# Will this change to a Trainium2 kernel pass its check?

The kernel runs 3 model parts in a row (pythia1b, helium, granmoe) on the 8 cores of one Trainium2 chip. It is written with Tile and Bass and kept as a source tree under src/, which a build step joins into one file. The check builds it, runs it in the instruction-level simulator with the race detector on, and compares the outputs with a reference. The source before the change passes.

## The change

~~~diff
--- a/src/granmoe/body.py
+++ b/src/granmoe/body.py
@@ -7,15 +7,14 @@
 from src.pythia1b import finish as p_finish
 from src.pythia1b import second
 FILL = 2
-def decode(k, lane_1, meanwhile):
+def decode(k, lane_1):
     k.act.preload_act_table_set("natural_log_exp_and_others")
     late, lane_0 = second.down_late(k, (0, 1, 2, 3)), h_finish.fold_on_dve(k, 0)
     values = prepare.sort_values(k)
     squared = project.inputs(k, 6)
     take(lane_1)
     h_body.send_lane(k, 1)
-    meanwhile(k)
-    project.root(k, 7, squared)
+    project.root(k, 4, squared)
     projected = project.products(k, 5)
     take(late, FILL)
     project.keep(k, 5, projected)
@@ -27,13 +26,13 @@
     take(values)
     take(lane_0)
     folded = h_finish.fold(k, 1, 0)
-    attend.sums(k, (6, 7), powers)
+    attend.sums(k, (6, 5), powers)
     halves = [(slice(96 * n, 96 * n + 96), k.a[f"rows_h{n}"][:, :OWN]) for n in range(2)]
     k.pieces_h = to_rows(k, k.a["own_h"], halves, 2, ("act", "dve"), folded, k.folded_h)
-    mixed = attend.mix(k, 5)
+    mixed = attend.mix(k, 1)
     k.part_z = attend.output(k, 4, mixed)
     finish.residual(k, 6)
 def late_rows(k):
-    p_finish.open_late(k, (5, 7))
-    k.pieces_late = p_finish.rows_late(k, (5, 7))
+    p_finish.open_late(k, (5, 0))
+    k.pieces_late = p_finish.rows_late(k, (5, 0))
 
--- a/src/helium/body.py
+++ b/src/helium/body.py
@@ -1,10 +1,12 @@
 from src.common import exchange
 from src.common.exchange import arrival, sent
 from src.common.fold import to_rows
-from src.common.shapes import EARLY
+from src.common.shapes import EARLY, OWN
 from src.helium import down, gate_up, norm
 from src.pythia1b import finish
 DOWN_BANKS = (0, 1, 2, 3)
+EARLY_BANK = 7
+LAST_BANK = 7
 def squares(k, lane):
     norm.squares(k, lane, sent(k, "part_b0"), sent(k, "part_b1"))
 def inputs(k):
@@ -15,7 +17,9 @@
 def gate_and_up(k):
     k.joined, k.gated = [None] * 7, [None] * 7
     k.act.preload_act_table_set("natural_log_exp_and_others")
+    opened = finish.residual(k, "early", EARLY_BANK)
     filled = gate_up.together(k, (0, 1, 2))
+    folded_early = finish.fold_early(k, EARLY_BANK, opened)
     norm.root(k, 1)
     k.act.preload_act_table_set("silu_and_others")
     gate_up.scale(k, 0, filled)
@@ -23,19 +27,21 @@
     for f in range(4):
         gate_up.join(k, f)
         gate_up.scale(k, f + 2, filled if f == 0 else gate_up.single(k, f + 2))
+        if f == 1:
+            early_rows(k, folded_early)
     gate_up.join(k, 4)
     gate_up.join(k, 5)
     gate_up.scale(k, 6, gate_up.single(k, 6))
     gate_up.join(k, 6)
     k.gate_up_done = k.now("pe")
+def early_rows(k, folded):
+    (k.piece_early,) = to_rows(k, k.a["own_early"], [(slice(0, EARLY), k.a["rows_early"][:, :OWN])], EARLY_BANK, ("act",), folded)
 def down_first(k):
     for d in range(3):
         down.product(k, d, DOWN_BANKS[d], range(6))
-    opened = finish.residual(k, "early", 4)
     for d in range(8):
-        bank = DOWN_BANKS[d % 4]
+        bank = LAST_BANK if d == 7 else DOWN_BANKS[d % 4]
         down.keep_part(k, d, bank, down.product(k, d, bank, range(6, 7) if d < 3 else range(7)), "act")
-    k.folded_early = finish.fold_early(k, 4, opened)
 def down_lane(k, lane):
     for n, d in enumerate(range(8 + lane, 16, 2)):
         bank = DOWN_BANKS[n % 4]
@@ -44,6 +50,4 @@
 def send_lane(k, lane):
     send = exchange.lane_of(k.a["send_h"], lane)
     exchange.scatter(k, f"part_h{lane}", send, k.a[f"recv_h{lane}"], k.now("act"), k.now("dve"), arrival(k, "gated"))
-def early_rows(k):
-    (k.piece_early,) = to_rows(k, k.a["own_early"], [(slice(0, EARLY), k.a["piece_early"])], 5, ("act",), k.folded_early)
 
--- a/src/pythia1b/plan.py
+++ b/src/pythia1b/plan.py
@@ -29,16 +29,15 @@
     ("recv_y0", "act", 6144, (P, 8, HALF), BF16, "down_b", "gate_up"),
     ("recv_y1", "act", 9216, (P, 8, HALF), BF16, "down_b", "gate_up"),
     ("send_early", "w1", 56832, (P, TILES, EARLY), BF16, "down_b", "hdown"),
-    ("recv_early", "act", 16896, (P, 8, 2 * EARLY), BF16, "down_b", "hdown"),
+    ("recv_early", "act", 16896, (P, 8, 2 * EARLY), BF16, "down_b", "gate_up"),
     ("send_late", "w1", 26624, (P, TILES, LATE), BF16, "hdown", "decode"),
     ("recv_late", "w1", 42496, (P, 8, 2 * LATE), BF16, "hdown", "decode"),
     ("own_b", "const", 4096, (P, 2, HALF), BF16, "down_b", "decode"),
-    ("own_early", "const", 4864, (P, 2, EARLY), BF16, "hdown", "decode"),
+    ("own_early", "const", 4864, (P, 2, EARLY), BF16, "gate_up", "gate_up"),
     ("fold_tmp", "act", 12288, (P, 2, 2 * EARLY), F32, "down_b", "decode"),
     ("piece_b", "act", 67712, (96, 2, OWN), BF16, "down_a", "hdown"),
-    ("piece_early", "w1", 37376, (P, OWN), BF16, "hdown", "decode"),
     ("rows_b", "act", 36864, (96, 2, 2048), BF16, "down_a", "gate_up"),
-    ("rows_early", "w1", 28672, (P, 2048), BF16, "hdown", "final"),
+    ("rows_early", "act", 45056, (P, 2048), BF16, "gate_up", "gate_up"),
     ("rows_late", "w1", 32768, (LATE, 2048), BF16, "hdown", "final"),
     ("gains", "const", 0, (P, 88), F32, "front", "final"),
     ("rows_8", "const", 4096, (9, 1024), BF16, "front", "front"),
--- a/src/schedule.py
+++ b/src/schedule.py
@@ -20,18 +20,18 @@
         layer_two(k)
         finish_first(k, section)
         store.rows_landed(k, section, "rows_b")
+        store.rows_landed(k, section, "rows_early")
     store.prompt_b(k)
+    store.prompt_early(k)
     with k.open("second") as section:
         forget_first(k)
         end_of_layer_two(k)
         layer_three(k)
-        store.rows_landed(k, section, "rows_early")
         section.finish("rows_h0", k.pieces_h[0])
         section.finish("rows_h1", k.pieces_h[1])
         section.finish("g_part recv_z", k.part_z)
         section.finish("g_rows", k.residual_kept)
         section.finish("rows_late", *k.pieces_late)
-    store.prompt_early(k)
     stored(k, "rows_h0", store.helium_0)
     stored(k, "rows_h1", store.helium_1)
     stored(k, "rows_late", store.prompt_late)
@@ -51,7 +51,6 @@
     section.finish("hid_a", k.hid_ready[0, 7])
     section.finish("mix_t", k.mixed)
     section.finish("own_b", k.folded_b)
-    section.finish("own_early", k.folded_early)
     section.finish("f_q f_k f_v", k.weights_folded)
     section.finish("keys_t", k.keys_repeated)
     section.finish("recv_y0 recv_y1", k.h_in_ready[1, 7])
@@ -64,7 +63,7 @@
     section.finish_loads("g_wo")
 def forget_first(k):
     k.hid_ready, k.joined = {key: None for key in k.hid_ready}, [None] * 7
-    k.mixed = k.folded_early = k.keys_repeated = k.cleared = k.kept = None
+    k.mixed = k.keys_repeated = k.cleared = k.kept = None
 def stored(k, rows, out):
     with k.open(rows) as section:
         store.rows_landed(k, section, rows)
@@ -103,22 +102,19 @@
     h_body.inputs(k)
     exchange.signal(k, "read", k.kept, *k.squared, k.h_in_ready[1, 7])
     h_body.gate_and_up(k)
+    exchange.to_root(k, [from_first_columns(k, "rows_early", k.piece_early, arrival(k, "y1"))])
     exchange.signal(k, "gated", k.gate_up_done)
     prepare.clear_parts(k)
     h_body.down_first(k)
     exchange.gather(k, "x", k.a["send_x"], k.a["recv_x"], k.shared, arrival(k, "read"))
 def end_of_layer_two(k):
-    k.stream.feed(g_load.past(k, "v_past", "v_stage"))
+    k.stream.feed(g_load.past(k, "v_past", "v_stage"), sent(k, "rows_early"))
     take(h_body.down_lane(k, 0))
     h_body.send_lane(k, 0)
-    h_body.early_rows(k)
-def early_rows_to_root(k):
-    early = exchange.Job("rows_early", [row_transfer(k.a["piece_early"], k.a["rows_early"])], (k.piece_early, arrival(k, "gated")))
-    exchange.to_root(k, [early])
 def layer_three(k):
     lane_1 = h_body.down_lane(k, 1)
     take(lane_1, 2)
-    g_body.decode(k, lane_1, early_rows_to_root)
+    g_body.decode(k, lane_1)
     second.send_late(k, k.late_parts, arrival(k, "gated"))
     g_body.late_rows(k)
     z = exchange.Job("z", [(lambda rank: k.a["recv_z"][:, rank, :], k.a["g_part"])], (k.part_z,), from_root=False)
~~~

## Review

The diff moves rows_early to a new pool offset and lifetime, and gives its banks, send and store new places. Which lines of src/ name rows_early, own_early, piece_early, recv_early, fold_early or from_first_columns, and so place, write or read these tiles before the change?

~~~text
$ grep -rnE 'rows_early|own_early|piece_early|recv_early|fold_early|folded_early|from_first_columns|prompt_early|row_transfer|rows_landed' src
src/schedule.py:2:from src.common.exchange import arrival, row_transfer, sent
src/schedule.py:22:        store.rows_landed(k, section, "rows_b")
src/schedule.py:28:        store.rows_landed(k, section, "rows_early")
src/schedule.py:34:    store.prompt_early(k)
src/schedule.py:54:    section.finish("own_early", k.folded_early)
src/schedule.py:67:    k.mixed = k.folded_early = k.keys_repeated = k.cleared = k.kept = None
src/schedule.py:70:        store.rows_landed(k, section, rows)
src/schedule.py:92:    second.down_early(k, range(0, 16, 2))
src/schedule.py:94:    halves = [row_transfer(k.a["piece_b"][:, n, :], k.a["rows_b"][:, n]) for n in range(2)]
src/schedule.py:116:    early = exchange.Job("rows_early", [row_transfer(k.a["piece_early"], k.a["rows_early"])], (k.piece_early, arrival(k, "gated")))
src/schedule.py:125:    rows = [from_first_columns(k, f"rows_h{n}", k.pieces_h[n]) for n in range(2)]
src/schedule.py:126:    exchange.to_root(k, [*rows, z, from_first_columns(k, "rows_late", *k.pieces_late)])
src/schedule.py:127:def from_first_columns(k, rows, *ready):
src/schedule.py:128:    return exchange.Job(rows, [row_transfer(k.a[rows][:, :OWN], k.a[rows])], ready, from_root=False)
src/common/exchange.py:68:def row_transfer(piece, rows):
src/common/store.py:4:def rows_landed(k, section, rows, *more):
src/common/store.py:12:def prompt_early(k):
src/common/store.py:13:    _rows(k, k.outs[0][:EARLY, :], k.a["rows_early"])
src/pythia1b/plan.py:32:    ("recv_early", "act", 16896, (P, 8, 2 * EARLY), BF16, "down_b", "hdown"),
src/pythia1b/plan.py:36:    ("own_early", "const", 4864, (P, 2, EARLY), BF16, "hdown", "decode"),
src/pythia1b/plan.py:39:    ("piece_early", "w1", 37376, (P, OWN), BF16, "hdown", "decode"),
src/pythia1b/plan.py:41:    ("rows_early", "w1", 28672, (P, 2048), BF16, "hdown", "final"),
src/pythia1b/finish.py:32:def fold_early(k, bank, opened):
src/pythia1b/finish.py:34:    take(sum_parts(k, k.a["recv_early"]))
src/pythia1b/second.py:39:def down_early(k, tiles):
src/pythia1b/second.py:43:    exchange.scatter(k, "part_early", both_lanes(k.a["send_early"]), k.a["recv_early"], k.now("act"), arrival(k, "y1"))
src/helium/body.py:38:    k.folded_early = finish.fold_early(k, 4, opened)
src/helium/body.py:48:    (k.piece_early,) = to_rows(k, k.a["own_early"], [(slice(0, EARLY), k.a["piece_early"])], 5, ("act",), k.folded_early)
~~~

The grep listed, among other places, schedule.py lines 22 to 34 and 127, exchange.py 68, store.py 4 to 13, plan.py 32 to 41, finish.py 32, second.py 43. What order do the sections and stores have in schedule.py?

~~~text
$ cat -n src/schedule.py | sed -n '1,80p'
1	from src.common import consts, exchange, store, vectors
2	from src.common.exchange import arrival, row_transfer, sent
3	from src.common.kit import take
4	from src.common.shapes import OWN
5	from src.granmoe import body as g_body
6	from src.granmoe import finish as g_finish
7	from src.granmoe import load as g_load
8	from src.granmoe import prepare
9	from src.granmoe import project
10	from src.helium import body as h_body
11	from src.helium import load as h_load
12	from src.pythia1b import load, norm, prompt, second
13	def run(k):
14	    with k.open("constants", ends=("pool",)):
15	        consts.emit(k)
16	        norm.constants(k)
17	        prepare.constants(k)
18	    with k.open("first") as section:
19	        layer_one(k)
20	        layer_two(k)
21	        finish_first(k, section)
22	        store.rows_landed(k, section, "rows_b")
23	    store.prompt_b(k)
24	    with k.open("second") as section:
25	        forget_first(k)
26	        end_of_layer_two(k)
27	        layer_three(k)
28	        store.rows_landed(k, section, "rows_early")
29	        section.finish("rows_h0", k.pieces_h[0])
30	        section.finish("rows_h1", k.pieces_h[1])
31	        section.finish("g_part recv_z", k.part_z)
32	        section.finish("g_rows", k.residual_kept)
33	        section.finish("rows_late", *k.pieces_late)
34	    store.prompt_early(k)
35	    stored(k, "rows_h0", store.helium_0)
36	    stored(k, "rows_h1", store.helium_1)
37	    stored(k, "rows_late", store.prompt_late)
38	    with k.open("final"):
39	        g_finish.fold(k, 1)
40	        exchange.all_sent(k)
41	    store.decoded(k)
42	def finish_first(k, section):
43	    section.finish("hid_b", k.keys_read)
44	    section.finish("h_hid h_root", k.joined[6])
45	    section.finish("h_down w_o w_down", k.now("pe"))
46	    for bank in k.banks[:4]:
47	        section.finish(f"bank{bank.number}", *bank.free)
48	    section.finish("x w_v w_q w_k h_a h_m w_up", k.up_done)
49	    section.finish("w_gate h_up_lo h_up_hi h_in0 h_in1 recv_b0 recv_b1", k.gate_up_done)
50	    section.finish("k_past", k.keys_read)
51	    section.finish("hid_a", k.hid_ready[0, 7])
52	    section.finish("mix_t", k.mixed)
53	    section.finish("own_b", k.folded_b)
54	    section.finish("own_early", k.folded_early)
55	    section.finish("f_q f_k f_v", k.weights_folded)
56	    section.finish("keys_t", k.keys_repeated)
57	    section.finish("recv_y0 recv_y1", k.h_in_ready[1, 7])
58	    section.finish("y_last", k.kept)
59	    section.finish("send_h recv_x", k.now("act"))
60	    section.finish("recv_z", k.parts_cleared)
61	    section.finish("g_x g_mix", k.cleared)
62	    section.finish("x_own", k.small["rest"].now())
63	    section.finish("rows_2", k.small["biases"].now())
64	    section.finish_loads("g_wo")
65	def forget_first(k):
66	    k.hid_ready, k.joined = {key: None for key in k.hid_ready}, [None] * 7
67	    k.mixed = k.folded_early = k.keys_repeated = k.cleared = k.kept = None
68	def stored(k, rows, out):
69	    with k.open(rows) as section:
70	        store.rows_landed(k, section, rows)
71	    out(k)
72	def layer_one(k):
73	    for sp_half, act_half in zip(load.prompt(k, 0), load.prompt(k, 1)):
74	        k.stream.load(k.sp, *sp_half)
75	        k.stream.load(k.act, *act_half)
76	    vectors.load_gains(k)
77	    vectors.load_small(k)
78	    k.stream.feed(load.projections(k) + load.up(k) + load.out(k))
79	    vectors.load_own(k)
80	    k.stream.feed(g_load.projections(k) + g_load.past(k, "k_past", "k_past"))
~~~

Lines 18 to 64 showed the section order and the finish calls, own_early's at line 54 among them, but the listing stopped at line 80, so from_first_columns was not shown. What do lines 81 to 128, named by the first grep, show of the order of sends, feeds and layers around the moved early rows?

~~~text
$ cat -n src/schedule.py | sed -n '81,129p'
81	    prompt.projections(k, prompt.front(k))
82	    k.stream.feed(h_load.gate(k) + h_load.up_low(k), k.k_filled)
83	    prompt.attention_and_up(k)
84	    k.hold(k.pool, k.softmax_done)
85	    project.clear(k)
86	    second.up_first_half(k)
87	    k.stream.feed(h_load.up_high(k), k.up_done)
88	    second.down_second_half(k)
89	    second.turn_keys(k)
90	    k.folded_b = [second.gather_half_b(k, lane) for lane in range(2)][-1]
91	    prepare.repeat_keys(k)
92	    second.down_early(k, range(0, 16, 2))
93	    second.turn_half_b(k, second.RESIDUAL_BANK)
94	    halves = [row_transfer(k.a["piece_b"][:, n, :], k.a["rows_b"][:, n]) for n in range(2)]
95	    exchange.to_root(k, [exchange.Job("rows_b", halves, (*k.pieces_b, arrival(k, "y1")))])
96	    second.send_early(k)
97	    k.stream.feed(h_load.down(k) + g_load.output(k), arrival(k, "y1"), sent(k, "y1"), sent(k, "rows_b"))
98	    project.keep_residual(k)
99	    prepare.load_library(k)
100	    h_body.squares(k, 0)
101	    h_body.squares(k, 1)
102	def layer_two(k):
103	    h_body.inputs(k)
104	    exchange.signal(k, "read", k.kept, *k.squared, k.h_in_ready[1, 7])
105	    h_body.gate_and_up(k)
106	    exchange.signal(k, "gated", k.gate_up_done)
107	    prepare.clear_parts(k)
108	    h_body.down_first(k)
109	    exchange.gather(k, "x", k.a["send_x"], k.a["recv_x"], k.shared, arrival(k, "read"))
110	def end_of_layer_two(k):
111	    k.stream.feed(g_load.past(k, "v_past", "v_stage"))
112	    take(h_body.down_lane(k, 0))
113	    h_body.send_lane(k, 0)
114	    h_body.early_rows(k)
115	def early_rows_to_root(k):
116	    early = exchange.Job("rows_early", [row_transfer(k.a["piece_early"], k.a["rows_early"])], (k.piece_early, arrival(k, "gated")))
117	    exchange.to_root(k, [early])
118	def layer_three(k):
119	    lane_1 = h_body.down_lane(k, 1)
120	    take(lane_1, 2)
121	    g_body.decode(k, lane_1, early_rows_to_root)
122	    second.send_late(k, k.late_parts, arrival(k, "gated"))
123	    g_body.late_rows(k)
124	    z = exchange.Job("z", [(lambda rank: k.a["recv_z"][:, rank, :], k.a["g_part"])], (k.part_z,), from_root=False)
125	    rows = [from_first_columns(k, f"rows_h{n}", k.pieces_h[n]) for n in range(2)]
126	    exchange.to_root(k, [*rows, z, from_first_columns(k, "rows_late", *k.pieces_late)])
127	def from_first_columns(k, rows, *ready):
128	    return exchange.Job(rows, [row_transfer(k.a[rows][:, :OWN], k.a[rows])], ready, from_root=False)
~~~

The first grep pointed to row_transfer at exchange.py line 68, and the diff calls to_root and sent on rows_early. Which semaphores, waits and queues do Job, to_root, scatter, signal, sent and arrival use, and how is a count shared between transfers?

~~~text
$ cat -n src/common/exchange.py | sed -n '1,80p'
1	from typing import NamedTuple
2	from concourse.libnrt import PhysicalAddress
3	from concourse.replica_groups import get_dma_mask_from_physical, logical_to_physical_core_id
4	from src.common.order import Mark
5	from src.common.shapes import CORES, OWN
6	NODE_CORES, ALL_ENGINES = 128, 16
7	class Port:
8	    def __init__(self, k, name):
9	        self.arrived, self.sent = (k.tc.alloc_semaphore(f"{kind}_{name}") for kind in ("arrived", "sent"))
10	        self.total, self.own = 0, k.pool.remote_dma_broadcast_local_sem_inc
11	def _open(k, name, after):
12	    port = k.ports[name] = Port(k, name)
13	    k.hold(k.pool, *after)
14	    return port
15	def _send(k, name, out, in_, after, **pattern):
16	    port = _open(k, name, after)
17	    inst = k.pool.remote_dma_broadcast_einops(out, in_, port.arrived, port.sent, **pattern)
18	    port.total = inst.ins.remote_sem_inc()
19	class Job(NamedTuple):
20	    name: str
21	    transfers: list
22	    after: tuple
23	    from_root: bool = True
24	def to_root(k, jobs):
25	    ports = [Port(k, job.name) for job in jobs]
26	    for port, job in zip(ports, jobs):
27	        senders = range(0 if job.from_root else 1, CORES)
28	        port.total, port.own = sum(_engines(r) for r in senders) * len(job.transfers), ALL_ENGINES * len(job.transfers)
29	        k.ports[job.name] = port
30	    for arm in k.pool.switch_core_id(n=NODE_CORES):
31	        rank = arm.logical % CORES
32	        root = PhysicalAddress.from_phys(logical_to_physical_core_id(arm.logical - rank))
33	        mask = get_dma_mask_from_physical(arm.pa.phys, root.phys)
34	        assert mask.bit_count() == _engines(rank)
35	        for port, job in zip(ports, jobs):
36	            for mark in job.after:
37	                k.pool.wait_ge(mark.sem, mark.value)
38	            sent = 0
39	            if rank or job.from_root:
40	                for to, source in job.transfers:
41	                    k.pool.remote_dma(to(rank), source, port.arrived, port.sent, root.pnc, root.rid, mask)
42	                    sent += _engines(rank)
43	            if rank:
44	                k.pool.sem_inc(port.arrived, port.total)
45	            if sent < port.own:
46	                k.pool.sem_inc(port.sent, port.own - sent)
47	def all_sent(k):
48	    for name in k.ports:
49	        k.hold(k.pool, sent(k, name))
50	def _engines(rank):
51	    return ALL_ENGINES if rank < CORES // 2 else 8
52	def arrival(k, name):
53	    return Mark(k.ports[name].arrived, k.ports[name].total, None)
54	def sent(k, name):
55	    return Mark(k.ports[name].sent, k.ports[name].own, None)
56	def signal(k, name, *after):
57	    port = _open(k, name, after)
58	    inst = k.pool.remote_sem_update_broadcast(port.arrived, port.sent)
59	    port.total = inst.ins.remote_sem_inc()
60	def scatter(k, name, send, recv, *after):
61	    _send(k, name, recv, send, after, rearrange="R p S t -> S p R t")
62	def lane_of(ap, lane):
63	    return ap.rearrange("p (i j) t -> p j i t", j=2)[:, lane]
64	def both_lanes(ap):
65	    return ap.rearrange("p (i j) t -> p i (j t)", j=2)
66	def gather(k, name, mine, every, *after):
67	    _send(k, name, every, mine, after, repeat="R p f -> S p R f")
68	def row_transfer(piece, rows):
69	    return lambda rank: rows[:, rank * OWN : (rank + 1) * OWN], piece
~~~

The schedule lines showed that line 111 feeds v_past and passes no mark before the change. Exchange lines 36 to 46 showed that rank 0 with from_root False waits for the job's marks, sends no row, and then bumps port.sent. What lies at act 45056 to 49152 in plan.py and during which phases?

~~~text
$ cat -n src/pythia1b/plan.py | sed -n '1,80p'
1	from src.common.arena import BF16, F32
2	from src.common.shapes import EARLY, HALF, LATE, OWN, P, T, TILES
3	BUFFERS = [
4	    ("x", "w1", 0, (P, 3, 2048), BF16, "front", "front"),
5	    ("w_v", "w1", 12288, (P, 2, 2048), BF16, "front", "qk"),
6	    ("w_q", "w1", 20480, (P, 2, 2048), BF16, "front", "qk"),
7	    ("w_k", "w1", 28672, (P, 2, 2048), BF16, "front", "qk"),
8	    ("h_a", "w1", 36864, (P, TILES, T), BF16, "front", "qk"),
9	    ("h_m", "w1", 49280, (P, TILES, T), BF16, "front", "up"),
10	    ("w_up", "w2", 0, (P, 2, 8192), BF16, "front", "up"),
11	    ("w_o", "w3", 0, (P, 2, 2048), BF16, "front", "decode"),
12	    ("w_down", "w3", 8192, (P, 8, 2048), BF16, "front", "decode"),
13	    ("hid_b", "act", 0, (P, 8, HALF), BF16, "attend", "down_b"),
14	    ("hid_a", "act", 3072, (P, 8, HALF), BF16, "up", "decode"),
15	    ("q_t", "act", 6144, (P, 2, T), BF16, "qk", "attend"),
16	    ("k_t", "act", 7680, (P, 2, T), BF16, "qk", "attend"),
17	    ("trig_raw", "act", 9216, (32, 2, T // 32, 32), BF16, "front", "qk"),
18	    ("junk", "act", 12288, (P, 2048), BF16, "front", "front"),
19	    ("v_r", "act", 13824, (P, 3, OWN), BF16, "qk", "attend"),
20	    ("probs", "act", 11520, (P, 3, T), BF16, "attend", "attend"),
21	    ("probs_t", "act", 9216, (P, 3, T), BF16, "attend", "attend"),
22	    ("mix_t", "act", 15360, (P, 2, T), BF16, "attend", "decode"),
23	    ("rope_tab", "act", 16896, (64, 2, T), BF16, "front", "attend"),
24	    ("rope_tmp", "act", 18432, (64, 2, T), F32, "attend", "attend"),
25	    ("x_own", "act", 66176, (P, 3, OWN), BF16, "front", "decode"),
26	    ("send_b", "act", 21504, (P, TILES, HALF), BF16, "down_b", "down_a"),
27	    ("recv_b0", "act", 27648, (P, 8, HALF), BF16, "front", "down_a"),
28	    ("recv_b1", "act", 30720, (P, 8, HALF), BF16, "front", "down_a"),
29	    ("recv_y0", "act", 6144, (P, 8, HALF), BF16, "down_b", "gate_up"),
30	    ("recv_y1", "act", 9216, (P, 8, HALF), BF16, "down_b", "gate_up"),
31	    ("send_early", "w1", 56832, (P, TILES, EARLY), BF16, "down_b", "hdown"),
32	    ("recv_early", "act", 16896, (P, 8, 2 * EARLY), BF16, "down_b", "hdown"),
33	    ("send_late", "w1", 26624, (P, TILES, LATE), BF16, "hdown", "decode"),
34	    ("recv_late", "w1", 42496, (P, 8, 2 * LATE), BF16, "hdown", "decode"),
35	    ("own_b", "const", 4096, (P, 2, HALF), BF16, "down_b", "decode"),
36	    ("own_early", "const", 4864, (P, 2, EARLY), BF16, "hdown", "decode"),
37	    ("fold_tmp", "act", 12288, (P, 2, 2 * EARLY), F32, "down_b", "decode"),
38	    ("piece_b", "act", 67712, (96, 2, OWN), BF16, "down_a", "hdown"),
39	    ("piece_early", "w1", 37376, (P, OWN), BF16, "hdown", "decode"),
40	    ("rows_b", "act", 36864, (96, 2, 2048), BF16, "down_a", "gate_up"),
41	    ("rows_early", "w1", 28672, (P, 2048), BF16, "hdown", "final"),
42	    ("rows_late", "w1", 32768, (LATE, 2048), BF16, "hdown", "final"),
43	    ("gains", "const", 0, (P, 88), F32, "front", "final"),
44	    ("rows_8", "const", 4096, (9, 1024), BF16, "front", "front"),
45	    ("rows_1", "const", 352, (4, P), BF16, "front", "front"),
46	    ("rows_2", "act", 68736, (15, OWN), BF16, "front", "decode"),
47	    ("pick_biases", "act", 69248, (3, P), BF16, "front", "decode"),
48	    ("bias", "const", 928, (P, 20), F32, "front", "final"),
49	    ("stats", "const", 1024, (P, 3, 24), F32, "front", "front"),
50	    ("moments", "const", 1312, (P, 3, 2), F32, "front", "front"),
51	    ("norm_scale", "const", 1344, (P, 3), F32, "front", "front"),
52	    ("act_sums", "const", 1376, (P, 4), F32, "front", "front"),
53	    ("row_max", "const", 1408, (P, 3, 2), F32, "front", "down_a"),
54	    ("row_sum", "const", 1440, (P, 3, 2), F32, "front", "down_a"),
55	]
56	GAIN_A, BIAS_A, GAIN_M, BIAS_M, GAIN_H, GAIN_G = 0, 16, 32, 48, 64, 80
57	B_Q, B_K, B_V, B_O, B_DOWN, B_UP, B_OUT = 0, 2, 4, 6, 8, 10, 18
~~~

Plan lines 29 to 41 place rows_b at act 36864 with 8192 bytes, so it ends at 45056, where the moved rows_early begins; the other plan files were not shown. Which other buffers of src/ lie in act or const, at which offsets and phases, and could they share 45056 to 49152 with rows_early?

~~~text
$ grep -rnE '\("[a-z_0-9]+", "(act|const)", [0-9]+|^ *PHASES|"gate_up", "hdown"|hdown.*decode.*final' src
src/common/arena.py:6:PHASES = ("front", "qk", "attend", "up", "down_b", "down_a", "gate_up", "hdown", "decode", "final")
src/common/consts.py:9:    ("ident", "const", 1856, (P, P), BF16, "front", "final"),
src/common/consts.py:10:    ("ones", "const", 2112, (P, P), BF16, "front", "final"),
src/common/consts.py:11:    ("causal", "const", 2368, (P, P), BF16, "front", "final"),
src/common/consts.py:12:    ("turn", "const", 2624, (64, 64), BF16, "front", "final"),
src/common/consts.py:13:    ("eps", "const", 2752, (P, 1), F32, "front", "final"),
src/common/consts.py:14:    ("eps_ln", "const", 2784, (P, 1), F32, "front", "final"),
src/pythia1b/plan.py:13:    ("hid_b", "act", 0, (P, 8, HALF), BF16, "attend", "down_b"),
src/pythia1b/plan.py:14:    ("hid_a", "act", 3072, (P, 8, HALF), BF16, "up", "decode"),
src/pythia1b/plan.py:15:    ("q_t", "act", 6144, (P, 2, T), BF16, "qk", "attend"),
src/pythia1b/plan.py:16:    ("k_t", "act", 7680, (P, 2, T), BF16, "qk", "attend"),
src/pythia1b/plan.py:17:    ("trig_raw", "act", 9216, (32, 2, T // 32, 32), BF16, "front", "qk"),
src/pythia1b/plan.py:18:    ("junk", "act", 12288, (P, 2048), BF16, "front", "front"),
src/pythia1b/plan.py:19:    ("v_r", "act", 13824, (P, 3, OWN), BF16, "qk", "attend"),
src/pythia1b/plan.py:20:    ("probs", "act", 11520, (P, 3, T), BF16, "attend", "attend"),
src/pythia1b/plan.py:21:    ("probs_t", "act", 9216, (P, 3, T), BF16, "attend", "attend"),
src/pythia1b/plan.py:22:    ("mix_t", "act", 15360, (P, 2, T), BF16, "attend", "decode"),
src/pythia1b/plan.py:23:    ("rope_tab", "act", 16896, (64, 2, T), BF16, "front", "attend"),
src/pythia1b/plan.py:24:    ("rope_tmp", "act", 18432, (64, 2, T), F32, "attend", "attend"),
src/pythia1b/plan.py:25:    ("x_own", "act", 66176, (P, 3, OWN), BF16, "front", "decode"),
src/pythia1b/plan.py:26:    ("send_b", "act", 21504, (P, TILES, HALF), BF16, "down_b", "down_a"),
src/pythia1b/plan.py:27:    ("recv_b0", "act", 27648, (P, 8, HALF), BF16, "front", "down_a"),
src/pythia1b/plan.py:28:    ("recv_b1", "act", 30720, (P, 8, HALF), BF16, "front", "down_a"),
src/pythia1b/plan.py:29:    ("recv_y0", "act", 6144, (P, 8, HALF), BF16, "down_b", "gate_up"),
src/pythia1b/plan.py:30:    ("recv_y1", "act", 9216, (P, 8, HALF), BF16, "down_b", "gate_up"),
src/pythia1b/plan.py:32:    ("recv_early", "act", 16896, (P, 8, 2 * EARLY), BF16, "down_b", "hdown"),
src/pythia1b/plan.py:35:    ("own_b", "const", 4096, (P, 2, HALF), BF16, "down_b", "decode"),
src/pythia1b/plan.py:36:    ("own_early", "const", 4864, (P, 2, EARLY), BF16, "hdown", "decode"),
src/pythia1b/plan.py:37:    ("fold_tmp", "act", 12288, (P, 2, 2 * EARLY), F32, "down_b", "decode"),
src/pythia1b/plan.py:38:    ("piece_b", "act", 67712, (96, 2, OWN), BF16, "down_a", "hdown"),
src/pythia1b/plan.py:40:    ("rows_b", "act", 36864, (96, 2, 2048), BF16, "down_a", "gate_up"),
src/pythia1b/plan.py:43:    ("gains", "const", 0, (P, 88), F32, "front", "final"),
src/pythia1b/plan.py:44:    ("rows_8", "const", 4096, (9, 1024), BF16, "front", "front"),
src/pythia1b/plan.py:45:    ("rows_1", "const", 352, (4, P), BF16, "front", "front"),
src/pythia1b/plan.py:46:    ("rows_2", "act", 68736, (15, OWN), BF16, "front", "decode"),
src/pythia1b/plan.py:47:    ("pick_biases", "act", 69248, (3, P), BF16, "front", "decode"),
src/pythia1b/plan.py:48:    ("bias", "const", 928, (P, 20), F32, "front", "final"),
src/pythia1b/plan.py:49:    ("stats", "const", 1024, (P, 3, 24), F32, "front", "front"),
src/pythia1b/plan.py:50:    ("moments", "const", 1312, (P, 3, 2), F32, "front", "front"),
src/pythia1b/plan.py:51:    ("norm_scale", "const", 1344, (P, 3), F32, "front", "front"),
(73 lines in all)
~~~

The grep showed 40 of 73 lines, so the plan lines of helium and granmoe stay open. Hazards named: bytes of rows_early at 45056, root's own columns lacking a wait before the store, v_past overwriting rows, banks 7, 4 and 5, own_early. In store.py lines 4 to 13, which marks and which ranks guard the store?

~~~text
$ cat -n src/common/store.py | sed -n '1,45p'
1	from src.common.exchange import arrival
2	from src.common.shapes import EARLY, HALF
3	from src.granmoe.config import PADDED, SEQS
4	def rows_landed(k, section, rows, *more):
5	    k.hold(k.sp, arrival(k, rows), *more)
6	    k.sp.clobber_nop([k.sp.lower_ap(k.a[rows])])
7	    section.finish(rows, k.done("sp", k.sp.nop()))
8	def _rows(k, out, rows):
9	    k.sp.dma_start(out=out, in_=rows, cond=k.is_root)
10	def prompt_b(k):
11	    _rows(k, k.outs[0][HALF:, :].rearrange("(n p) d -> p n d", p=96), k.a["rows_b"])
12	def prompt_early(k):
13	    _rows(k, k.outs[0][:EARLY, :], k.a["rows_early"])
14	def prompt_late(k):
15	    _rows(k, k.outs[0][EARLY:HALF, :], k.a["rows_late"])
16	def helium_0(k):
17	    _rows(k, k.outs[1][:96, :], k.a["rows_h0"])
18	def helium_1(k):
19	    _rows(k, k.outs[1][96:, :], k.a["rows_h1"])
20	def decoded(k):
21	    for i in range(4):
22	        (k.act, k.sp)[i % 2].dma_start(out=k.outs[2][:, 256 * i : 256 * i + 256], in_=k.a["g_out"][PADDED * i : PADDED * i + SEQS, :])
~~~

Store line 5 holds sp on arrival and on any marks passed in *more, and schedule line 22's new sibling passes no piece mark; exchange lines 27 to 28 leave rank 0 out of that total. Whether the section orders root's own write is open. Where are open, finish, hold and done defined, and which buffers sit at act 36000 to 49999?

~~~text
$ grep -rnE 'def (open|finish|finish_loads|hold|done|now|feed|to_rows|single)\(|^class |"act", (3[6-9]|4[0-9])[0-9]{3},|"const", 4[0-9]{3}|v_stage' src
src/schedule.py:111:    k.stream.feed(g_load.past(k, "v_past", "v_stage"))
src/common/kit.py:7:class Kit:
src/common/kit.py:20:    def open(self, name, ends=("pe", "act", "dve")):
src/common/kit.py:22:    def hold(self, engine, *marks):
src/common/kit.py:24:    def done(self, engine, inst):
src/common/kit.py:30:    def now(self, engine):
src/common/arena.py:10:class Buffer:
src/common/arena.py:20:class Arena:
src/common/stream.py:3:class Stream:
src/common/stream.py:16:    def feed(self, loads, *after):
src/common/order.py:3:class Mark(NamedTuple):
src/common/order.py:7:class Count:
src/common/order.py:14:    def now(self):
src/common/order.py:16:class Bank:
src/common/order.py:19:class Past(dict):
src/common/order.py:22:class Section:
src/common/order.py:25:    def finish(self, names, *marks):
src/common/order.py:28:    def finish_loads(self, names):
src/common/order.py:69:def hold(k, engine, marks):
src/common/fold.py:16:def to_rows(k, own, pieces, bank, engines, *ready):
src/common/exchange.py:7:class Port:
src/common/exchange.py:19:class Job(NamedTuple):
src/pythia1b/plan.py:35:    ("own_b", "const", 4096, (P, 2, HALF), BF16, "down_b", "decode"),
src/pythia1b/plan.py:36:    ("own_early", "const", 4864, (P, 2, EARLY), BF16, "hdown", "decode"),
src/pythia1b/plan.py:40:    ("rows_b", "act", 36864, (96, 2, 2048), BF16, "down_a", "gate_up"),
src/pythia1b/plan.py:44:    ("rows_8", "const", 4096, (9, 1024), BF16, "front", "front"),
src/granmoe/plan.py:6:    ("k_past", "act", 36864, (ROWS, SEQS, LANES * HEAD), BF16, "front", "down_b"),
src/granmoe/plan.py:7:    ("v_stage", "act", 36864, (ROWS, SEQS, LANES * HEAD), BF16, "hdown", "decode"),
src/granmoe/plan.py:9:    ("g_wq", "act", 49152, (P, TILES, 2 * HEAD), BF16, "front", "up"),
src/granmoe/plan.py:14:    ("keys_t", "act", 49152, (P, PAIRS, COLUMNS), BF16, "down_b", "decode"),
src/granmoe/prepare.py:45:        k.hold(k.dve, k.loaded["v_stage"])
src/granmoe/prepare.py:46:        source = k.a["v_stage"].rearrange("p b (l e) -> p l b e", l=LANES)[:, lane]
src/build.py:43:class Module:
src/helium/gate_up.py:27:def single(k, f):
~~~

The grep pointed to order.py lines 22 to 69 for Section and hold, and showed k_past (front to down_b) and v_stage (hdown to decode) at act 36864, neither of them in phase gate_up. Do Section.finish and the section's end order the root's own ACT write before the sp store?

~~~text
$ cat -n src/common/order.py | sed -n '1,80p'
1	from typing import NamedTuple
2	ENGINES = ("pe", "act", "dve", "pool", "sp")
3	class Mark(NamedTuple):
4	    sem: object
5	    value: int
6	    section: str | None
7	class Count:
8	    def __init__(self, k, name, step=1):
9	        self.k, self.sem, self.step, self.value = k, k.tc.alloc_semaphore(name), step, 0
10	    def mark(self, inst):
11	        inst.then_inc(self.sem, self.step)
12	        self.value += self.step
13	        return self.now()
14	    def now(self):
15	        return Mark(self.sem, self.value, self.k.section.name)
16	class Bank:
17	    def __init__(self, number):
18	        self.number, self.free = number, ()
19	class Past(dict):
20	    def __missing__(self, name):
21	        return None
22	class Section:
23	    def __init__(self, k, name, ends):
24	        self.k, self.name, self.ends, self.finished = k, name, ends, {}
25	    def finish(self, names, *marks):
26	        for name in names.split():
27	            self.finished[name] = marks
28	    def finish_loads(self, names):
29	        for name in names.split():
30	            self.finished[name] = self.k.stream.marks(name)
31	    def __enter__(self):
32	        k = self.k
33	        assert k.section is None
34	        k.section, k.seen = self, {}
35	        for count in k.all_counts():
36	            count.value = 0
37	        for bank in k.banks:
38	            bank.free = ()
39	        k.a.touched.clear()
40	        k.loaded = Past()
41	        self.done = {}
42	        k.tc.no_sync_barrier()
43	        self.critical = k.tc.tile_critical(name=self.name, done=self.done)
44	        self.critical.__enter__()
45	        return self
46	    def __exit__(self, kind, value, trace):
47	        k = self.k
48	        if kind is None:
49	            self.list_done()
50	        k.section = None
51	        stop = self.critical.__exit__(kind, value, trace)
52	        if kind is None:
53	            k.tc.no_sync_barrier()
54	        return stop
55	    def list_done(self):
56	        k = self.k
57	        ends = [k.counts[name].now() for name in self.ends if k.counts[name].value]
58	        lists = {(m.sem, m.value): [] for marks in self.finished.values() for m in marks}
59	        free = {f"bank{b.number}": b.free for b in k.banks}
60	        for name in sorted(k.a.touched):
61	            marks = self.finished.get(name) or free.get(name) or ends
62	            for mark in marks:
63	                assert mark.section == self.name, f"{name}: finished at a mark of section {mark.section}"
64	                lists.setdefault((mark.sem, mark.value), []).append(k.a.whole(name))
65	        for c in k.all_counts():
66	            if c.value:
67	                lists.setdefault((c.sem, c.value), [])
68	        self.done.update(lists)
69	def hold(k, engine, marks):
70	    for mark in marks:
71	        if mark is None:
72	            continue
73	        assert mark.section in (None, k.section.name), f"a mark of section {mark.section} is waited for in {k.section.name}"
74	        key = (id(engine), id(mark.sem))
75	        if k.seen.get(key, 0) < mark.value:
76	            engine.wait_ge(mark.sem, mark.value)
77	            k.seen[key] = mark.value
~~~

Order lines 57 to 66 give a finished tile only the marks passed to finish, so rows_early carries only sp's nop mark, and the barrier lines are named no_sync. The earlier grep pointed to fold.py line 16. Which engine writes root's columns in to_rows, and does any wait there reach sp?

~~~text
$ cat -n src/common/fold.py | sed -n '1,40p'
1	from src.common.kit import ALU
2	from src.common.shapes import CORES, P
3	def add_parts(k, out, recv):
4	    for r in range(CORES):
5	        last = k.pe.matmul(out, k.a["ident"], recv[:, r, :], start=False, stop=r == CORES - 1, skip_group_check=True)
6	    return k.done("pe", last)
7	def sum_parts(k, recv):
8	    width = recv.shape[-1]
9	    tmp = k.a["fold_tmp"][:, :, :width]
10	    pairs = recv.rearrange("p (q r) t -> p q r t", r=2)
11	    k.hold(k.dve, k.now("dve"))
12	    yield k.settle("dve", k.dve.tensor_tensor(tmp, pairs[:, 0], pairs[:, 1], ALU.add))
13	    for q in range(2, CORES // 2):
14	        yield k.settle("dve", k.dve.tensor_tensor(tmp, tmp, pairs[:, q], ALU.add))
15	    yield k.settle("dve", k.dve.tensor_tensor(tmp[:, 0, :], tmp[:, 0, :], tmp[:, 1, :], ALU.add))
16	def to_rows(k, own, pieces, bank, engines, *ready):
17	    n, one = pieces[0][0].stop - pieces[0][0].start, len(set(engines)) == 1
18	    banks = [bank if one else bank + m for m in range(len(pieces))]
19	    for b in set(banks):
20	        k.bank(b)
21	    k.hold(k.pe, *ready)
22	    outs = [k.a.bf16(bank, n, len(pieces), 2, P)[:, m] if one else k.a.bf16(banks[m], n, 2, P) for m in range(len(pieces))]
23	    turned, marks = [], []
24	    for (tokens, _), out in zip(pieces, outs):
25	        for j in range(2):
26	            last = k.pe.transpose(out[:, j, :], own[:, j, tokens], k.a["ident"])
27	        turned.append(k.done("pe", last))
28	    for m, (_, piece) in enumerate(pieces):
29	        on, copy = (k.dve, k.dve.tensor_copy) if engines[m] == "dve" else (k.act, k.act.copy)
30	        k.hold(on, turned[-1 if one else m])
31	        marks.append(k.done(engines[m], copy(piece.rearrange("p (q j) -> p j q", j=2), outs[m])))
32	    for b in set(banks):
33	        k.release(b, marks[-1] if one else marks[banks.index(b)])
34	    return marks
~~~

Fold.py lines 21 to 34, with the call in the diff, show ACT copying root's columns into rows_early[:, :OWN] for engines ("act",), with holds on pe and on, none on sp. Which lines of src/ put anything on sp that could wait for ACT?

~~~text
$ grep -rnE 'k\.sp\b|"sp"|self\.sp\b|BANKS? =|k\.bank\(|queue|no_sync|tile_critical' src
src/schedule.py:74:        k.stream.load(k.sp, *sp_half)
src/common/warm.py:3:    k.bank(bank)
src/common/kit.py:11:        self.pool, self.sp = tc.nc.gpsimd, tc.nc.sync
src/common/arena.py:9:BANKS = 8
src/common/stream.py:7:    def load(self, queue, name, out, in_, *after):
src/common/stream.py:10:        k.hold(queue, *after)
src/common/stream.py:12:            k.hold(queue, slot.now())
src/common/stream.py:13:        k.loaded[name] = slot.mark(queue.dma_start(out=out, in_=in_))
src/common/stream.py:18:            self.load(self.k.sp, name, out, in_, *after)
src/common/order.py:2:ENGINES = ("pe", "act", "dve", "pool", "sp")
src/common/order.py:42:        k.tc.no_sync_barrier()
src/common/order.py:43:        self.critical = k.tc.tile_critical(name=self.name, done=self.done)
src/common/order.py:53:            k.tc.no_sync_barrier()
src/common/vectors.py:21:        k.small["biases"].mark(k.sp.dma_start(out=out, in_=in_))
src/common/vectors.py:23:        k.small["biases"].mark(k.sp.dma_start(out=k.a["row_trig"][:, n, :], in_=k.ins["granmoe_" + name][:, :]))
src/common/vectors.py:26:        k.small["trig"].mark(k.sp.dma_start(out=k.a["trig_raw"][:, n], in_=v))
src/common/vectors.py:28:    rank = k.sp.partition_id()
src/common/vectors.py:31:    k.small["rest"].mark(k.sp.dma_start(out=k.a["x_own"], in_=own))
src/common/vectors.py:42:    k.bank(bank)
src/common/vectors.py:51:    k.bank(bank)
src/common/fold.py:20:        k.bank(b)
src/common/store.py:5:    k.hold(k.sp, arrival(k, rows), *more)
src/common/store.py:6:    k.sp.clobber_nop([k.sp.lower_ap(k.a[rows])])
src/common/store.py:7:    section.finish(rows, k.done("sp", k.sp.nop()))
src/common/store.py:9:    k.sp.dma_start(out=out, in_=rows, cond=k.is_root)
src/common/store.py:22:        (k.act, k.sp)[i % 2].dma_start(out=k.outs[2][:, 256 * i : 256 * i + 256], in_=k.a["g_out"][PADDED * i : PADDED * i + SEQS, :])
src/pythia1b/spread.py:11:        k.bank(bank_of(pair))
src/pythia1b/mlp.py:13:    k.bank(bank)
src/pythia1b/mlp.py:20:        k.bank(bank)
src/pythia1b/mlp.py:46:    k.bank(bank)
src/pythia1b/project.py:5:Q_BANK, K_BANK = 2, 4
src/pythia1b/project.py:9:        k.bank(0)
src/pythia1b/project.py:10:        k.bank(1)
src/pythia1b/project.py:21:            k.bank(bank + e)
src/pythia1b/rope.py:4:    k.bank(bank)
src/pythia1b/prompt.py:5:UP_BANKS = (6, 6, 7, 7, 0, 2, 3, 0)
src/pythia1b/finish.py:12:    k.bank(bank)
src/pythia1b/finish.py:38:        k.bank(bank)
src/pythia1b/attend.py:8:    k.bank(bank)
src/pythia1b/attend.py:31:    k.bank(bank)
(59 lines in all)
~~~

The sp lines printed name no wait on ACT outright; possible marks enter at store line 5 and, for loads on sp, at stream lines 10 and 18, though 19 of 59 lines were cut and banks 4, 5 and 7 in gate_up stayed unshown. Where in lib is tile_critical defined, and how is its parameter done typed?

~~~text
$ grep -rnE 'def tile_critical|def clobber_nop|def no_sync_barrier|done: |done\[|done\.items|in done|done is not None|done semaphore|clobber_nop' lib/concourse
(library or docs, not printed)
~~~

The last grep pointed to tile_critical in tile_rust.pyi, line 849, whose parameter done (line 854) is typed as a dict from a semaphore and a value to a list of AP; whether those are the complete waits, and what clobber_nop adds, was not shown. Order lines 57 to 66 give rows_early only the sp mark. Does the run find a race between root's ACT copy and the store?

## Verdict

1. The change moves rows_early to act 45056, writes each core's columns there directly, and sends with from_root False.
2. Before, ACT wrote piece_early; rank 0 also sent it (exchange.py 28, 39 to 42), so arrival covered all eight pieces, root's included.
3. Now fold.py 29 to 31 makes ACT copy root's columns into rows_early[:, :OWN]. Lines 27 to 28 of exchange.py count ranks 1 to 7 only. Root's pool waits for the piece (36 to 37), but adds nothing to arrived.
4. store.py 5 holds sp on arrival only, as the new call passes no piece mark. Line 7 finishes rows_early at sp's nop, and order.py 61 uses that mark in place of the ACT end. The rows_h0 path instead finishes at pieces_h (schedule.py 29), then opens another section. So root's store at store.py 9 likely reads columns that ACT's copy has not been ordered before: the heaviest risk, weighed as firing. That lib adds no other wait is likely, not read.
5. Memory: rows_b takes 36864 to 45056, keys_t starts at 49152, and v_stage starts at hdown. v_past waits for sent; root's overwrite after its store rests on Tile, unread. The clearance of k_past before y1 is open.
6. Open: banks 4, 5 and 7 in gate_up, and other banks in decode. own_early falls to the section's ends (order.py 61).

Forecast: data race.

## The check

~~~text
tile_stack_pythia1b_helium_granmoe.py: 42 modules, 1681 lines
E   concourse.bass_interp.WorkerRaceCondition: Worker process crashed during simulation: 1 (exit code 1)
E   Worker 1 raised bass_rust.RaceCondition: Single-core race (core 0)
E   READ(timed_kernel/rows_early_2926) without proper synchronization with prior op WRITE(timed_kernel/rows_early_2926) which is Activation instruction #106, but this READ is only synchronized with Activation instructions through #97. The current op is SDMA packets on HWDGE queue of SP (qSPDynamicHW) engines 0,1,2,3,4,5,6,7,8,9,10,11,12,13,14,15 (#55 on engine 0).
E   Prior Instruction I-2931 : ACT TensorCopy wait:S[count_pe]>=91 out=[dt.bfloat16@timed_kernel/rows_early_2926_set:[[2048, 128], [1, 2], [2, 128]]] in=[dt.bfloat16@bank7_set:[[1024, 128], [1, 256]]]  update:S[count_act]++1 layer=timed_kernel
E   Current Instruction I-3897 :  SP DMACopy out=[dt.bfloat16@out_0_set:R[SP_tmp_6777][[2048, 128], [1, 2048]], R64[SP_bcreg1_lo:SP_bcreg1_hi]] in=[dt.bfloat16@timed_kernel/rows_early_2926_set:[[2048, 128], [1, 2048]], R64[SP_bcreg1_lo:SP_bcreg1_hi]] queue=qSPDynamicHW mode=Copy oob_is_err=False cce_op=AluOpType.bypass single_packet=False ant_dge_precooked=True  update:S[DMAHW1_88]+=16 layer=timed_kernel
E   Prior WRITE AP: PhysicalAccessPattern(ap=[[2048, 128], [1, 2], [2, 128]], offset=0, dtype=dt.bfloat16, dynamic_ap_info=None, memref='timed_kernel/rows_early_2926', memsetref='timed_kernel/rows_early_2926_set', shape_register=None, bass_ap=None)
E   Current READ AP: PhysicalAccessPattern(ap=[[2048, 128], [1, 2048]], offset=0, dtype=dt.bfloat16, dynamic_ap_info=None, memref='timed_kernel/rows_early_2926', memsetref='timed_kernel/rows_early_2926_set', shape_register=None, bass_ap=None)
E   Shadow view of prior WRITE:1470
E   Shadow view of current READ:1669
E   Prior Instruction Traceback:
E     File "test_sim_stack_pythia1b_helium_granmoe.py", line 1161, in test_tile_stack_pythia1b_helium_granmoe
E       _rtest()
E     File "test_sim_stack_pythia1b_helium_granmoe.py", line 867, in test_tile_stack_pythia1b_helium_granmoe
E       _ret = tile_stack_pythia1b_helium_granmoe_kernel(tc, ins, outs)
E     File "src/main.py:23, in tile_stack_pythia1b_helium_granmoe_kernel
E       schedule__run(k)
E     File "src/schedule.py:20, in schedule__run
E       schedule__layer_two(k)
E     File "src/schedule.py:104, in schedule__layer_two
E       helium_body__gate_and_up(k)
E     File "src/helium/body.py:31, in helium_body__gate_and_up
E       helium_body__early_rows(k, folded_early)
E     File "src/helium/body.py:38, in helium_body__early_rows
E       (k.piece_early,) = common_fold__to_rows(k, k.a["own_early"], [(slice(0, common_shapes__EARLY), k.a["rows_early"][:, :common_shapes__OWN])], helium_body__EARLY_BANK, ("act",), folded)
E     File "src/common/fold.py:31, in common_fold__to_rows
E       marks.append(k.done(engines[m], copy(piece.rearrange("p (q j) -> p j q", j=2), outs[m])))
E   Current Instruction Traceback:
E     File "test_sim_stack_pythia1b_helium_granmoe.py", line 1161, in test_tile_stack_pythia1b_helium_granmoe
E       _rtest()
E     File "test_sim_stack_pythia1b_helium_granmoe.py", line 867, in test_tile_stack_pythia1b_helium_granmoe
E       _ret = tile_stack_pythia1b_helium_granmoe_kernel(tc, ins, outs)
E     File "src/main.py:23, in tile_stack_pythia1b_helium_granmoe_kernel
E       schedule__run(k)
E     File "src/schedule.py:25, in schedule__run
E       common_store__prompt_early(k)
E     File "src/common/store.py:13, in common_store__prompt_early
E       common_store___rows(k, k.outs[0][:common_shapes__EARLY, :], k.a["rows_early"])
E     File "src/common/store.py:9, in common_store___rows
E       k.sp.dma_start(out=out, in_=rows, cond=k.is_root)
E   caused by RuntimeError: in instruction I-3897: OpDebugInfo(OpDebugInfoData { op_name: None, tensorizer_id: None, filename: Some("tile_stack_pythia1b_helium_granmoe.py"), lineno: Some(343), bass_funcname: Some("common_store___rows"), kernel_name: Some("test_tile_stack_pythia1b_helium_granmoe:timed_kernel"), 
1 failed
~~~

## Finding the cause

The run answered yes: the detector names ACT's copy of fold.py line 31 and the store of store.py line 9 on rows_early, core 0. The earlier grep placed hold, done and now at kit.py lines 22 to 30. Does done return a mark that hold accepts on sp within section first?

~~~text
$ cat -n src/common/kit.py | sed -n '7,50p'
7	class Kit:
8	    def __init__(self, tc, arena, ins, outs):
9	        self.tc, self.nc, self.a, self.ins, self.outs = tc, tc.nc, arena, ins, outs
10	        self.pe, self.act, self.dve = tc.nc.tensor, tc.nc.scalar, tc.nc.vector
11	        self.pool, self.sp = tc.nc.gpsimd, tc.nc.sync
12	        self.counts = {name: Count(self, "count_" + name) for name in ENGINES}
13	        self.banks = [Bank(b) for b in range(8)]
14	        self.section, self.seen = None, {}
15	        self.stream = Stream(self)
16	        self.small = {name: Count(self, "small_" + name, step=16) for name in ("gains", "trig", "biases", "rest")}
17	        self.loaded, self.ports, self.squared = {}, {}, ()
18	    def all_counts(self):
19	        return [*self.counts.values(), *self.stream.slots, *self.small.values()]
20	    def open(self, name, ends=("pe", "act", "dve")):
21	        return Section(self, name, ends)
22	    def hold(self, engine, *marks):
23	        hold(self, engine, marks)
24	    def done(self, engine, inst):
25	        return self.counts[engine].mark(inst)
26	    def settle(self, engine, inst):
27	        mark = self.done(engine, inst)
28	        self.hold(getattr(self, engine), mark)
29	        return mark
30	    def now(self, engine):
31	        return self.counts[engine].now()
32	    def bank(self, number):
33	        self.hold(self.pe, *self.banks[number].free)
34	        self.banks[number].free = ()
35	    def release(self, number, *marks):
36	        self.banks[number].free += marks
37	def take(steps, n=99):
38	    for _ in islice(steps, n):
39	        pass
~~~

Kit lines 22 to 25 answer yes: done returns a mark of count_act, and hold forwards to order.py lines 69 to 77, which accept a mark of the open section. Lines 22 to 23 of schedule.py run inside section first, where piece_early is marked. Does an sp wait on piece_early cure the race, and does anything else fail after it?

The detector names, on core 0, a READ of rows_early by an SP DMA (store.py line 9, from prompt_early) against the WRITE by ACT's copy at fold.py line 31, called from early_rows; the read is synchronized with ACT through #97, the copy is #106. ACT writes the first OWN columns of root. With from_root False, exchange.py lines 27 to 28 total ranks 1 to 7, so the arrived semaphore can reach its total before root's copy has run. store.py line 5 holds sp on that arrival alone, and line 7 gives rows_early sp's nop as its finish mark. The change set it off with store.rows_landed(k, section, "rows_early") in section first without the piece mark, after from_first_columns replaced the self-send that arrival had covered.

~~~diff
--- a/src/schedule.py
+++ b/src/schedule.py
@@ -20,7 +20,7 @@
         layer_two(k)
         finish_first(k, section)
         store.rows_landed(k, section, "rows_b")
-        store.rows_landed(k, section, "rows_early")
+        store.rows_landed(k, section, "rows_early", k.piece_early)
     store.prompt_b(k)
     store.prompt_early(k)
     with k.open("second") as section:
~~~

The added wait on count_act puts root's copy before sp's nop and so before the store, which should cure the named race. The kernel likely passes; the bank use in gate_up and the overwrite by v_past on root remain unread, so a different failure is possible.

~~~text
tile_stack_pythia1b_helium_granmoe.py: 42 modules, 1681 lines
Relative error of output 0 in the simulator: 4.123e-03
Relative error of output 1 in the simulator: 4.885e-03
Relative error of output 2 in the simulator: 4.939e-03
1 passed
~~~

## Why

In the changed kernel, root's columns of rows_early come from ACT's copy at fold.py line 31 instead of root's transfer to itself. With from_root False, exchange.py lines 27 to 28 total the arrived semaphore over ranks 1 to 7, leaving root's copy out. store.py line 5 held sp on this arrival alone, and line 7 finished rows_early at sp's nop. The run raised RaceCondition on core 0: the SP DMA of store.py line 9 was synchronized with ACT through #97, and the copy was #106. With k.piece_early passed to rows_landed, the one edit, the check passed.

In these runs, the store of rows_early held where sp's wait covered root's own columns, by the arrival total or by k.piece_early, and failed where it covered ranks 1 to 7 alone.

Read before the verdict: src/schedule.py:1-80, src/schedule.py:81-129, src/common/exchange.py:1-80, src/pythia1b/plan.py:1-80, src/common/store.py:1-45, src/common/order.py:1-80, src/common/fold.py:1-40.
